# Will this change to a Trainium2 kernel pass its check?

The kernel runs 3 model parts in a row (granite350, mixerl, yuan) on the 8 cores of one Trainium2 chip. It is written with Tile and Bass and kept as a source tree under src/, which a build step joins into one file. The check builds it, runs it in the instruction-level simulator with the race detector on, and compares the outputs with a reference. The source before the change passes.

## The change

~~~diff
--- a/src/common/stream.py
+++ b/src/common/stream.py
@@ -5,8 +5,12 @@
     if ready:
         queue.wait_ge(*ready)
     queue.dma_start(out=dst, in_=src).then_inc(k.load[name], 16)
-def trickle(k, loads, pause):
+def trickle(k, loads, window):
+    counts, shown = {}, []
     for load in loads:
+        if len(shown) >= window:
+            k.nc.sync.wait_ge(*shown[-window])
         issue(k, load)
-        k.nc.sync.nop(cycle_cnt=pause)
+        counts[load[0]] = counts.get(load[0], 0) + 1
+        shown.append((k.load[load[0]], 16 * counts[load[0]]))
 
--- a/src/granite350/ffn.py
+++ b/src/granite350/ffn.py
@@ -46,7 +46,7 @@
 def down(k, t, at, left):
     nc, m = k.nc, k.t
     pe, act, dve, pool = at
-    nc.tensor.wait_ge(k.load["w_d"], 16)
+    nc.tensor.wait_ge(k.load["w_d"], 64)
     nc.tensor.wait_ge(*left["turned", t])
     pair = left["down banks", t] = [None, None]
     for half in range(2):
--- a/src/granite350/front.py
+++ b/src/granite350/front.py
@@ -1,5 +1,6 @@
 from src.common import banks, pe as group
 from src.common.isa import A, BF, F, P
+from src.granite350.plan import SETS
 SLOTS = 3
 def turn(k, t, on_act, at, left):
     nc, m, s = k.nc, k.t, t % SLOTS
@@ -7,7 +8,7 @@
     bank = left["front", t] = banks.take(k, left)
     b, to = k.banks[bank][:].bitcast(BF), m.g_xt[:, s].rearrange("p c n -> p (c n)")
     nc.tensor.wait_ge(*left["ident"])
-    nc.tensor.wait_ge(k.load[f"x{t}"], 16)
+    nc.tensor.wait_ge(k.load[f"x{t}"], 16 * SETS[f"x{t}"])
     group.turn(nc, b, [m.g_x[:, t, c::8] for c in range(8)], m.ident).then_inc(k.pe, 1)
     if not on_act:
         nc.vector.wait_ge(k.pe, pe + 1)
--- a/src/granite350/plan.py
+++ b/src/granite350/plan.py
@@ -7,22 +7,23 @@
     "granite350_w_gate": (None, ALL), "granite350_w_up": (None, ALL), "granite350_w_down": (ALL, None), "granite350_g_m": (ALL,),
 }
 OUT = [(0, 3), (3, 5), (5, 8)]
-SETS = {"w_qkv": 3, "g_a": 1, "cs0": 2, "cs1": 2, "xs": 1, "rows": 8, "w_o": 1, "w_gu": 2, "w_d": 1, **{f"x{t}": 1 for t in range(8)}}
+SETS = {"w_qkv": 3, "g_a": 1, "cs0": 2, "cs1": 2, "xs": 1, "rows": 8, "w_o": 1, "w_gu": 2, "w_d": 4, **{f"x{t}": 1 if t < 4 else 2 for t in range(8)}}
+def sources(k):
+    g = {n[len("granite350_") :]: v for n, v in k.ins.items() if n.startswith("granite350_")}
+    return g, lambda name: g[name].rearrange("(c p) n -> p c n", p=P)
+def tables(k, name, a, b):
+    return [(name, None, k.t.g_cs[:, a:b, i], sources(k)[1](n)[:, a:b]) for i, n in enumerate(("cos", "sin"))]
 def loads(k):
     m = k.t
-    g = {n[len("granite350_") :]: v for n, v in k.ins.items() if n.startswith("granite350_")}
-    rows = lambda name: g[name].rearrange("(c p) n -> p c n", p=P)
+    g, rows = sources(k)
     def x(*tiles):
         return [(f"x{t}", None, m.g_x[:, t], g["x"][t * P : t * P + P]) for t in tiles]
     def row(to, name):
         src = k.ins[name].rearrange("(c p) -> c p", p=P)
         return "rows", None, m.rows[ROWS[to] : ROWS[to] + src.shape[0], :], src
-    def tables(name, a, b):
-        for i, n in enumerate(("cos", "sin")):
-            yield name, None, m.g_cs[:, a:b, i], rows(n)[:, a:b]
     yield from x(0)
     yield "g_a", None, m.g_gain[:], g["g_a"].rearrange("(p c) -> p c", p=P)
-    yield from tables("cs0", 0, 3)
+    yield from tables(k, "cs0", 0, 3)
     for n, a, b in (("w_q", 0, 128), ("w_k", 128, 192), ("w_v", 192, 256)):
         yield "w_qkv", None, m.g_wqkv[:, :, a:b], g[n].rearrange("(p c) n -> p c n", p=P)
     yield from x(1, 2)
@@ -36,7 +37,11 @@
         yield row(to, n)
     own = k.ins["mixerl_g_c0"].rearrange("(c p) -> c p", p=P)[bass.ds(core, 1)]
     yield "rows", None, m.rows[ROWS["g_own"] : ROWS["g_own"] + 1, :], own
-    yield "w_d", None, m.g_wd[:], rows("w_down")
-    yield from tables("cs1", 3, 8)
-    yield from x(4, 5, 6, 7)
+def later(k):
+    m = k.t
+    g, rows = sources(k)
+    out = tables(k, "cs1", 3, 8)
+    for t in range(4, 8):
+        out += [(f"x{t}", None, m.g_x[:, t, a : a + 512], g["x"][t * P : t * P + P, a : a + 512]) for a in (0, 512)]
+    return out + [("w_d", None, m.g_wd[:, c, a : a + 512], rows("w_down")[:, c, a : a + 512]) for c in range(2) for a in (0, 512)]
 
--- a/src/granite350/scales.py
+++ b/src/granite350/scales.py
@@ -1,10 +1,11 @@
 from src.common import rms
 from src.common.isa import F
 from src.granite350.config import EPS
+from src.granite350.plan import SETS
 def squares(k, t, at, left):
     nc, m = k.nc, k.t
     pe, act, dve, pool = at
-    nc.scalar.wait_ge(k.load[f"x{t}"], 16)
+    nc.scalar.wait_ge(k.load[f"x{t}"], 16 * SETS[f"x{t}"])
     nc.scalar.wait_ge(*left["junk"])
     nc.scalar.activation(out=m.g_junk[:], in_=m.g_x[:, t], func=F.Square, scale=2.0**-5, accum_out=m.g_ss[:, t : t + 1]).then_inc(k.act, 1)
     left["squares", t] = left["junk"] = (k.act, act + 1)
--- a/src/schedule.py
+++ b/src/schedule.py
@@ -20,7 +20,7 @@
 def run(k):
     for load in granite_plan.loads(k):
         stream.issue(k, load)
-    stream.trickle(k, mixer_plan.loads(k) + yuan_plan.loads(k), 500)
+    stream.trickle(k, granite_plan.later(k) + mixer_plan.loads(k) + yuan_plan.loads(k), 3)
     left = {"free": tuple((b, (k.pe, 0)) for b in range(8))}
     left["junk"], left["rotation"] = (k.act, 0), (k.dve, 0)
     at = (0, 0, 0, 0)
~~~

## Review

The change paces later loads on the sync queue by waits on load semaphores instead of nops, and moves w_d, cs1 and x4 to x7 into that stream. What do issue and trickle in src/common/stream.py do before the change, and which queue does each load use?

~~~text
$ cat -n src/common/stream.py | sed -n '1,40p'
1	ON_ACT = ("g_a", "cs0")
2	def issue(k, load):
3	    name, ready, dst, src = load
4	    queue = k.nc.scalar if name in ON_ACT else k.nc.sync
5	    if ready:
6	        queue.wait_ge(*ready)
7	    queue.dma_start(out=dst, in_=src).then_inc(k.load[name], 16)
8	def trickle(k, loads, pause):
9	    for load in loads:
10	        issue(k, load)
11	        k.nc.sync.nop(cycle_cnt=pause)
~~~

What does src/schedule.py run, and what order do the loads and the engine programs have there?

~~~text
$ cat -n src/schedule.py | sed -n '1,80p'
1	from src import order, outputs
2	from src.common import consts, stream
3	from src.granite350 import attend, ffn, finish as granite_finish, front, output, plan as granite_plan, prepare, scales
4	from src.mixerl import channels, finish as mixer_finish, norm, plan as mixer_plan, prepare as mixer_prepare, tokens
5	from src.yuan import down, fold, gate, plan as yuan_plan
6	STEPS = {
7	    "consts": consts.emit, "clear": consts.clear, "home": outputs.send, "show": outputs.show,
8	    "prepare": prepare.fold, "others": prepare.others, "squares": scales.squares, "scales": scales.scales,
9	    "turn": front.turn, "project": front.project, "rotate": front.rotate, "split": front.split,
10	    "peak": attend.peak, "row": attend.row, "score": attend.score, "value": attend.value, "norm": attend.norm, "mix": attend.mix,
11	    "send": output.send_mix, "resid": output.residual, "rturn": output.turn,
12	    "gscale": ffn.scales, "gate": ffn.gate, "hid": ffn.hidden, "hturn": ffn.turn, "down": ffn.down, "dsend": ffn.send_parts, "add": granite_finish.add,
13	    "mvec": mixer_prepare.spread, "mstat": norm.stats, "mcenter": norm.center, "mscale": norm.scale, "mup": tokens.up, "mdn": tokens.down,
14	    "mout": tokens.hand_out, "mprep": channels.prepare, "mdev": channels.deviations, "mrow": channels.rows, "mcup": channels.up, "mcor": channels.correct,
15	    "mbias": channels.add_bias, "mcdn": channels.down,
16	    "madd": mixer_finish.add, "mhand": mixer_finish.hand_over,
17	    "diag": fold.diagonals, "fold": fold.fold, "yscale": gate.scales, "yrow": gate.rows, "ygate": gate.gate, "yact": gate.activate, "yhid": gate.hidden,
18	    "ydn": down.down, "yadd": down.add,
19	}
20	def run(k):
21	    for load in granite_plan.loads(k):
22	        stream.issue(k, load)
23	    stream.trickle(k, mixer_plan.loads(k) + yuan_plan.loads(k), 500)
24	    left = {"free": tuple((b, (k.pe, 0)) for b in range(8))}
25	    left["junk"], left["rotation"] = (k.act, 0), (k.dve, 0)
26	    at = (0, 0, 0, 0)
27	    for what, *args in order.ORDER:
28	        at = STEPS[what](k, *args, at, left)
~~~

The diff shows three edited waits on load semaphores. Which lines of src/ touch k.load, SETS, trickle, later or a plan's loads function?

~~~text
$ grep -rnE '\.load\b|SETS|trickle|later\(|loads\(' src
src/main.py:11:        k = kit.open_kit(tc, ins, [*granite_plan.SETS, *mixer_plan.SETS, *yuan_plan.SETS])
src/schedule.py:21:    for load in granite_plan.loads(k):
src/schedule.py:23:    stream.trickle(k, mixer_plan.loads(k) + yuan_plan.loads(k), 500)
src/common/kit.py:7:    k.load = {name: nc.alloc_semaphore(f"load {name}") for name in sets}
src/common/stream.py:7:    queue.dma_start(out=dst, in_=src).then_inc(k.load[name], 16)
src/common/stream.py:8:def trickle(k, loads, pause):
src/granite350/output.py:16:    nc.tensor.wait_ge(k.load["w_o"], 16)
src/granite350/output.py:19:    nc.vector.wait_ge(k.load["xs"], 16)
src/granite350/front.py:10:    nc.tensor.wait_ge(k.load[f"x{t}"], 16)
src/granite350/front.py:33:    nc.gpsimd.wait_ge(k.load["cs0" if t < 3 else "cs1"], 32)
src/granite350/plan.py:10:SETS = {"w_qkv": 3, "g_a": 1, "cs0": 2, "cs1": 2, "xs": 1, "rows": 8, "w_o": 1, "w_gu": 2, "w_d": 1, **{f"x{t}": 1 for t in range(8)}}
src/granite350/plan.py:11:def loads(k):
src/granite350/ffn.py:15:    nc.tensor.wait_ge(k.load["w_gu"], 32)
src/granite350/ffn.py:49:    nc.tensor.wait_ge(k.load["w_d"], 16)
src/granite350/prepare.py:6:    nc.vector.wait_ge(k.load["g_a"], 16)
src/granite350/prepare.py:9:        engine.wait_ge(k.load["w_qkv"], 48)
src/granite350/prepare.py:22:    nc.tensor.wait_ge(k.load["rows"], 128)
src/granite350/scales.py:7:    nc.scalar.wait_ge(k.load[f"x{t}"], 16)
src/mixerl/tokens.py:9:        nc.tensor.wait_ge(k.load["w_tu"], 48)
src/mixerl/tokens.py:28:    nc.tensor.wait_ge(k.load["w_td"], 32)
src/mixerl/plan.py:5:SETS = {"vec": 3, "w_tu": 3, "w_td": 2, "w_up": 8, "w_dn": 8}
src/mixerl/plan.py:6:def loads(k):
src/mixerl/channels.py:8:    nc.tensor.wait_ge(k.load["w_up"], 128)
src/mixerl/channels.py:92:    nc.tensor.wait_ge(k.load["w_dn"], 128)
src/mixerl/prepare.py:5:    nc.tensor.wait_ge(k.load["vec"], 48)
src/yuan/down.py:8:    nc.tensor.wait_ge(k.load["wd"], 384)
src/yuan/plan.py:5:SETS = {**{f"w{c}": 8 for c in range(8)}, "wd": 24}
src/yuan/plan.py:6:def loads(k):
src/yuan/fold.py:20:        engine.wait_ge(k.load[f"w{c}"], 128)
~~~

The grep showed yuan SETS of 8 per w name and 24 for wd. Which ready waits, names and order do the yuan loads carry, and does any wait depend on engine work that needs the loads behind it?

~~~text
$ cat -n src/yuan/plan.py | sed -n '1,50p'
1	from src.common.isa import P
2	from src.yuan.config import BLOCKS, HIDDEN, STAGES
3	ALL = ("core_a", "core_b", "hbm")
4	SPEC = {"yuan_w_gate": (None, ALL), "yuan_w_up": (None, ALL), "yuan_w_down": (ALL, None)}
5	SETS = {**{f"w{c}": 8 for c in range(8)}, "wd": 24}
6	def loads(k):
7	    m = k.t
8	    out = []
9	    for c in range(8):
10	        for half, to, row in ((0, m.y_w[:, c], c * P), (1, m.y_stage[:, c % STAGES], 1024 + c * P)):
11	            for i, n in enumerate(("yuan_w_gate", "yuan_w_up")):
12	                ready = (k.fold, 4 * (c - STAGES) + 2 * i + 2) if half and c >= STAGES else None
13	                for a in (0, HIDDEN // 2):
14	                    out.append((f"w{c}", ready, to[:, i * HIDDEN + a : i * HIDDEN + a + HIDDEN // 2], k.ins[n][row : row + P, a : a + HIDDEN // 2]))
15	    for j, (a, n) in enumerate(BLOCKS):
16	        out += [("wd", None, m.y_wd[0:n, j, b : b + 512], k.ins["yuan_w_down"][a : a + n, b : b + 512]) for b in range(0, 2048, 512)]
17	    return out
~~~

The wait on shown[-window] names a count of 16 times the loads of that name up to and including that one. Which lines of docs tie a wait on a partial count to several DMAs in flight on one semaphore?

~~~text
$ grep -rnE 'SemaphoreRace|partial (count|wait)|semaphore race|(same|one|shared) semaphore|in issue order|complete[s]? (in|out of)' docs
(library or docs, not printed)
~~~

05-dma-engines.md line 152 speaks of two DMAs in flight sharing one semaphore. What does that page say of the partial wait and of a queue's finish order?

~~~text
$ cat -n docs/trainium-docs/engines/05-dma-engines.md | sed -n '140,170p'
(library or docs, not printed)
~~~

05-dma-engines.md line 152 says that, with two transfers in flight on one semaphore, a wait for the first one's count can pass before the first is complete. Which lines of lib/concourse speak of a wait on a pooled or shared DMA semaphore or of the detector's refusal?

~~~text
$ grep -rnE '[Rr]ace detector|race_detector\.(wait|check|on_)|pooled threshold|detect_race|in flight.{0,60}sem' lib/concourse
(library or docs, not printed)
~~~

The yuan loads carry stage waits on k.fold, and the grep on k.load placed a wait for the w loads at src/yuan/fold.py line 20. Which engines raise k.fold, and does fold wait for anything but the w loads that stand ahead on nc.sync?

~~~text
$ cat -n src/yuan/fold.py | sed -n '1,50p'
1	from src.common import banks, columns, pe as group
2	from src.common.isa import A, F
3	from src.yuan.config import HIDDEN, STAGES
4	HALF = HIDDEN // 2
5	def diagonals(k, c, at, left):
6	    nc, m = k.nc, k.t
7	    pe, act, dve, pool = at
8	    nc.gpsimd.wait_ge(*left["columns"])
9	    if "diagonals read" in left:
10	        nc.gpsimd.wait_ge(*left["diagonals read"])
11	    for q in range(2):
12	        nc.gpsimd.tensor_scalar(out=m.y_dg[:, q], in0=m.ident[:], scalar1=columns.col(k, "y_g", 8 * q + c), scalar2=None, op0=A.mult).then_inc(k.pool, 1)
13	    left["diagonals", c] = (k.pool, pool + 2)
14	    return pe, act, dve, pool + 2
15	def fold(k, c, h, on_pe, at, left):
16	    nc, m = k.nc, k.t
17	    pe, act, dve, pool = at
18	    for engine in (nc.tensor,) if on_pe else (nc.scalar, nc.vector):
19	        engine.wait_ge(*left["diagonals", c] if on_pe else left["columns"])
20	        engine.wait_ge(k.load[f"w{c}"], 128)
21	    for i in range(2):
22	        n, a = 4 * c + 2 * h + i, h * HIDDEN + i * HALF
23	        w, second, part = m.y_w[:, c, a : a + HALF], m.y_stage[:, c % STAGES, a : a + HALF], m.y_fold[:, i]
24	        if on_pe:
25	            bank = banks.take(k, left)
26	            b = k.banks[bank][:, 0:HALF]
27	            group.product(nc, b, [(m.y_dg[:, 0], w), (m.y_dg[:, 1], second)]).then_inc(k.pe, 1)
28	            pe += 1
29	            engine, copy = (nc.scalar, nc.scalar.copy) if i == 0 else (nc.vector, nc.vector.tensor_copy)
30	            engine.wait_ge(k.pe, pe)
31	            if n > 0:
32	                engine.wait_ge(k.fold, n)
33	            copy(w, b).then_inc(k.fold, 1)
34	            banks.give(left, bank, (k.fold, n + 1))
35	            left["diagonals read"] = (k.pe, pe)
36	        else:
37	            if n > 1:
38	                nc.scalar.wait_ge(k.fold, n - 1)
39	            nc.scalar.activation(out=part, in_=w, func=F.Copy, scale=columns.col(k, "y_g", c)).then_inc(k.act, 1)
40	            act += 1
41	            nc.vector.wait_ge(k.act, act)
42	            if n > 0:
43	                nc.vector.wait_ge(k.fold, n)
44	            nc.vector.scalar_tensor_tensor(out=w, in0=second, scalar=columns.col(k, "y_g", 8 + c), in1=part, op0=A.mult, op1=A.add).then_inc(k.fold, 1)
45	    return pe, act, dve, pool
~~~

The order of steps decides whether fold stands behind squares of x4 to x7 on its engines. What order does src/order.py give for squares, turn, down and fold?

~~~text
$ grep -rnE . src/order.py
1:ORDER = [
2:    ("consts",), ("turn", 0, 0), ("squares", 0), ("scales", 0), ("clear", 0), ("clear", 1), ("clear", 2), ("prepare",), ("turn", 1, 1), ("clear", 3),
3:    ("project", 0), ("squares", 1), ("turn", 2, 0), ("scales", 1), ("squares", 2), ("project", 1), ("rotate", 0), ("squares", 3), ("scales", 2),
4:    ("project", 2), ("rotate", 1), ("split", 0), ("scales", 3), ("split", 1), ("rotate", 2), ("peak", 0, 0), ("split", 2), ("row", 0), ("peak", 1, 0),
5:    ("turn", 3, 1), ("score", 0, 0), ("row", 1), ("peak", 2, 0), ("peak", 2, 1), ("others",), ("value", 0, 0), ("score", 1, 0), ("norm", 0),
6:    ("row", 2), ("mix", 0), ("value", 1, 0), ("score", 2, 0), ("norm", 1), ("send", 0), ("score", 2, 1), ("mix", 1), ("value", 2, 0), ("value", 2, 1),
7:    ("project", 3), ("norm", 2), ("send", 1), ("squares", 4), ("mix", 2), ("rotate", 3), ("turn", 4, 0), ("split", 3), ("scales", 4), ("turn", 5, 1),
8:    ("send", 2), ("resid", 0), ("project", 4), ("rturn", 0), ("resid", 1), ("mvec",), ("rotate", 4), ("rturn", 1), ("squares", 5), ("turn", 6, 0),
9:    ("resid", 2), ("scales", 5), ("peak", 3, 0), ("project", 5), ("rturn", 2), ("rotate", 5), ("gate", 0), ("squares", 6), ("scales", 6),
10:    ("gscale", 0), ("split", 4), ("gscale", 1), ("gate", 1), ("hid", 0), ("split", 5), ("gscale", 2), ("hturn", 0), ("gate", 2), ("hid", 1),
11:    ("squares", 7), ("down", 0), ("hid", 2), ("scales", 7), ("hturn", 1), ("project", 6), ("dsend", 0), ("down", 1), ("rotate", 6), ("hturn", 2),
12:    ("down", 2), ("dsend", 1), ("split", 6), ("turn", 7, 1), ("dsend", 2), ("peak", 3, 1), ("add", 0), ("project", 7), ("row", 3), ("rotate", 7),
13:    ("peak", 4, 0), ("add", 1), ("split", 7), ("mstat", 0), ("mstat", 1), ("score", 3, 0), ("peak", 4, 1), ("mprep", 0), ("mprep", 1), ("add", 2),
14:    ("mstat", 2), ("fold", 0, 0, 0), ("value", 3, 0), ("score", 3, 1), ("mprep", 2), ("home", 0), ("mcenter", 0), ("value", 3, 1), ("mcenter", 1),
15:    ("mscale", 0), ("mprep", 3), ("mscale", 1), ("norm", 3), ("fold", 0, 1, 0), ("mup", 0), ("diag", 1), ("mup", 1), ("mcenter", 2), ("mix", 3),
16:    ("peak", 4, 2), ("mscale", 2), ("peak", 4, 3), ("send", 3), ("fold", 1, 0, 1), ("mup", 2), ("row", 4), ("peak", 5, 0), ("peak", 5, 1), ("mdn",),
17:    ("score", 4, 0), ("score", 4, 1), ("score", 4, 2), ("value", 4, 0), ("resid", 3), ("value", 4, 1), ("value", 4, 2), ("norm", 4), ("mout",),
18:    ("peak", 5, 2), ("peak", 5, 3), ("rturn", 3), ("mix", 4), ("fold", 1, 1, 1), ("send", 4), ("diag", 2), ("row", 5), ("peak", 6, 0), ("peak", 6, 1),
19:    ("score", 5, 0), ("score", 5, 1), ("score", 5, 2), ("peak", 6, 2), ("value", 5, 0), ("peak", 6, 3), ("value", 5, 1), ("fold", 2, 0, 1),
20:    ("value", 5, 2), ("row", 6), ("gscale", 3), ("norm", 5), ("peak", 7, 0), ("gate", 3), ("fold", 2, 1, 0), ("mdev",), ("mix", 5), ("score", 6, 0),
21:    ("mcup", 0), ("hid", 3), ("send", 5), ("fold", 3, 0, 0), ("mcup", 1), ("mrow",), ("mbias",), ("mcup", 2), ("fold", 3, 1, 0), ("diag", 4),
22:    ("mcor", 0), ("mcor", 1), ("mcup", 3), ("hturn", 3), ("value", 6, 0), ("mcor", 2), ("peak", 7, 1), ("mcor", 3), ("down", 3), ("mcdn", 0),
23:    ("dsend", 3), ("mcdn", 1), ("mcdn", 2), ("resid", 4), ("resid", 5), ("score", 6, 1), ("madd", 0), ("add", 3), ("mhand", 0), ("rturn", 4),
24:    ("rturn", 5), ("value", 6, 1), ("score", 6, 2), ("madd", 1), ("score", 6, 3), ("peak", 7, 2), ("mhand", 1), ("value", 6, 2), ("value", 6, 3),
25:    ("norm", 6), ("peak", 7, 3), ("fold", 4, 0, 1), ("mix", 6), ("madd", 2), ("send", 6), ("row", 7), ("gscale", 4), ("gscale", 5), ("fold", 4, 1, 1),
26:    ("gate", 4), ("hid", 4), ("fold", 5, 0, 0), ("gate", 5), ("fold", 5, 1, 0), ("diag", 6), ("hturn", 4), ("hid", 5), ("score", 7, 0),
27:    ("score", 7, 1), ("down", 4), ("dsend", 4), ("resid", 6), ("hturn", 5), ("value", 7, 0), ("value", 7, 1), ("score", 7, 2), ("score", 7, 3),
28:    ("down", 5), ("rturn", 6), ("value", 7, 2), ("dsend", 5), ("value", 7, 3), ("norm", 7), ("fold", 6, 0, 1), ("mix", 7), ("send", 7), ("yscale",),
29:    ("add", 4), ("fold", 6, 1, 0), ("diag", 7), ("home", 1), ("gscale", 6), ("fold", 7, 0, 1), ("gate", 6), ("fold", 7, 1, 0), ("hid", 6),
30:    ("ygate", 0), ("yrow",), ("ygate", 1), ("yact", 0), ("yact", 1), ("yhid", 0), ("ygate", 2), ("yact", 2), ("yhid", 1), ("ygate", 3), ("yact", 3),
31:    ("yhid", 2), ("ygate", 4), ("yact", 4), ("yhid", 3), ("ygate", 5), ("yact", 5), ("yhid", 4), ("yhid", 5), ("hturn", 6), ("ydn", 0, 0),
32:    ("ydn", 0, 1), ("ydn", 1, 0), ("yadd", 0, 0), ("ydn", 1, 1), ("yadd", 0, 1), ("add", 5), ("down", 6), ("yadd", 1, 0), ("dsend", 6), ("resid", 7),
33:    ("rturn", 7), ("yadd", 1, 1), ("add", 6), ("gate", 7), ("gscale", 7), ("hid", 7), ("hturn", 7), ("down", 7), ("dsend", 7), ("add", 7),
34:    ("home", 2), ("show", 0), ("show", 1), ("show", 2), ("show", 3), ("show", 4),
35:]
~~~

fold.py raises k.fold on ACT and DVE after the w loads ahead on nc.sync, and order.py puts squares 7 before fold 4, so no wait cycle shows. Which lib lines tie a count raised by several transfers to a race report?

~~~text
$ grep -rnE 'SemaphoreRace|(counts?|increments?|waits?|threshold)[^.]{0,80}(race (report|detector)|detector (reports|refuses|flags|raises))|(race )?detector[^.]{0,100}(increment|semaphore|threshold|wait)' lib/concourse
(library or docs, not printed)
~~~

The grep pointed to integration.py line 438. What does it say the race detector rejects?

~~~text
$ cat -n lib/concourse/kernels/custom_comms/integration.py | sed -n '425,450p'
(library or docs, not printed)
~~~

Which lines of 05-dma-engines.md speak of the order in which transfers of one queue or ring finish?

~~~text
$ grep -rnE 'same (queue|ring)|one (queue|ring)|FIFO|in order|out of order' docs/trainium-docs/engines/05-dma-engines.md
(library or docs, not printed)
~~~

05-dma-engines.md lines 425 to 427 say that one queue gives later transfers no guarantee over earlier writes. On these lines the first pacing wait, cs1 at 16 with both cs1 transfers in flight, is the open ambiguity. Does the detector report it?

## Verdict

1. The change moves cs1, x4 to x7 and w_d into trickle, splits x4 to x7 and w_d, and replaces the nops with waits on the load issued three places earlier.
2. Readers: the waits listed above at front.py line 10 and scales.py line 7 rise to 32 on x4 to x7, the one at ffn.py line 49 rises to 64, and the one at front.py line 33 keeps 32. These are full counts, so the data reads stay guarded.
3. Queue: fold.py needs w loads that stand ahead of each fold-gated load, order.py puts squares 7 before fold 4, and the pacing waits name loads already issued. No wait cycle was found.
4. Heaviest risk: the old trickle waited on no load count. The new order is cs1, cs1, x4, x4. Before the second x4, nc.sync waits for cs1 at 16 while both cs1 loads, 16 each, are in flight. 05-dma-engines.md line 152 says that with two DMAs in flight on one semaphore such a wait can pass before the first is complete, since increments from the second count too; line 425 says that within one queue of one DMA engine a later descriptor's completion leaves open whether an earlier one's write is done. The same holds within w_d and the yuan names. The detector's own rule was not read; it likely reports a SemaphoreRace at the first such wait.

Forecast: semaphore race.

## The check

~~~text
tile_stack_granite350_mixerl_yuan.py: 38 modules, 1263 lines
E   concourse.bass_interp.WorkerRaceCondition: Worker process crashed during simulation: 1 (exit code 1), 2 (exit code 1), 3 (exit code 1), 4 (exit code 1), 5 (exit code 1), 6 (exit code 1), 7 (exit code 1), 8 (exit code 1)
E   Worker 1 raised bass_rust.SemaphoreRace: SP (I-229) waits for semaphore $108 load cs1 >= 16, which can be met by SP (I-225) (incremented it to 16) and also by SP (I-226) (incremented it to 32): on hardware the wait may pass after either.
E   (The other workers' errors are in this exception's `raised`, and on stderr.)
1 failed
~~~

## Finding the cause

The check named SP I-229 waiting for cs1 at 16, met by I-225 and I-226, so the pacing count is ambiguous. How does the changed trickle stand in src/common/stream.py, line by line?

~~~text
$ cat -n src/common/stream.py | sed -n '1,20p'
1	ON_ACT = ("g_a", "cs0")
2	def issue(k, load):
3	    name, ready, dst, src = load
4	    queue = k.nc.scalar if name in ON_ACT else k.nc.sync
5	    if ready:
6	        queue.wait_ge(*ready)
7	    queue.dma_start(out=dst, in_=src).then_inc(k.load[name], 16)
8	def trickle(k, loads, window):
9	    counts, shown = {}, []
10	    for load in loads:
11	        if len(shown) >= window:
12	            k.nc.sync.wait_ge(*shown[-window])
13	        issue(k, load)
14	        counts[load[0]] = counts.get(load[0], 0) + 1
15	        shown.append((k.load[load[0]], 16 * counts[load[0]]))
~~~

The summary printed one worker's report in full. Which reports by the other workers does check.log hold, and does any name a semaphore other than load cs1?

~~~text
$ grep -rnE 'SemaphoreRace|RaceCondition|raised|Deadlock|deadlock' check.log
29:bass_rust.SemaphoreRace: SP (I-229) waits for semaphore $108 load cs1 >= 16, which can be met by SP (I-225) (incremented it to 16) and also by SP (I-226) (incremented it to 32): on hardware the wait may pass after either.
43:bass_rust.SemaphoreRace: SP (I-229) waits for semaphore $108 load cs1 >= 16, which can be met by SP (I-225) (incremented it to 16) and also by SP (I-226) (incremented it to 32): on hardware the wait may pass after either.
57:bass_rust.SemaphoreRace: SP (I-229) waits for semaphore $108 load cs1 >= 16, which can be met by SP (I-225) (incremented it to 16) and also by SP (I-226) (incremented it to 32): on hardware the wait may pass after either.
71:bass_rust.SemaphoreRace: SP (I-229) waits for semaphore $108 load cs1 >= 16, which can be met by SP (I-225) (incremented it to 16) and also by SP (I-226) (incremented it to 32): on hardware the wait may pass after either.
85:bass_rust.SemaphoreRace: SP (I-229) waits for semaphore $108 load cs1 >= 16, which can be met by SP (I-225) (incremented it to 16) and also by SP (I-226) (incremented it to 32): on hardware the wait may pass after either.
99:bass_rust.SemaphoreRace: SP (I-229) waits for semaphore $108 load cs1 >= 16, which can be met by SP (I-225) (incremented it to 16) and also by SP (I-226) (incremented it to 32): on hardware the wait may pass after either.
113:bass_rust.SemaphoreRace: SP (I-229) waits for semaphore $108 load cs1 >= 16, which can be met by SP (I-225) (incremented it to 16) and also by SP (I-226) (incremented it to 32): on hardware the wait may pass after either.
127:bass_rust.SemaphoreRace: SP (I-229) waits for semaphore $108 load cs1 >= 16, which can be met by SP (I-225) (incremented it to 16) and also by SP (I-226) (incremented it to 32): on hardware the wait may pass after either.
141:E   concourse.bass_interp.WorkerRaceCondition: Worker process crashed during simulation: 1 (exit code 1), 2 (exit code 1), 3 (exit code 1), 4 (exit code 1), 5 (exit code 1), 6 (exit code 1), 7 (exit code 1), 8 (exit code 1)
142:E   Worker 1 raised bass_rust.SemaphoreRace: SP (I-229) waits for semaphore $108 load cs1 >= 16, which can be met by SP (I-225) (incremented it to 16) and also by SP (I-226) (incremented it to 32): on hardware the wait may pass after either.
143:E   (The other workers' errors are in this exception's `raised`, and on stderr.)
~~~

The log shows the same report for cs1 from all eight workers, with no other semaphore named, and trickle stands as in the diff. Does a pacing wait on every load issued so far under the oldest outstanding name clear the report?

The report names SP I-229, a wait on load cs1 for 16, which I-225 and I-226 can both meet. In src/common/stream.py line 12 waits for shown[-window], whose count from line 15 is 16 times the loads of that name up to that one. With window 3 the list begins cs1, cs1, x4, so before the fourth load the wait asks for 16 while two cs1 loads of 16 each are in flight. Either can supply it. The change set this off by replacing the nop with this wait. The same pattern would follow wherever neighbours share a name, such as w_d, w_up, w_dn, w0 to w7 and wd. A wait for 16 times all loads of the name issued so far has one meaning.

~~~diff
--- a/src/common/stream.py
+++ b/src/common/stream.py
@@ -6,11 +6,13 @@
         queue.wait_ge(*ready)
     queue.dma_start(out=dst, in_=src).then_inc(k.load[name], 16)
 def trickle(k, loads, window):
-    counts, shown = {}, []
+    counts, flying = {}, []
     for load in loads:
-        if len(shown) >= window:
-            k.nc.sync.wait_ge(*shown[-window])
+        if len(flying) >= window:
+            old = flying[0]
+            k.nc.sync.wait_ge(k.load[old], 16 * counts[old])
+            flying = [name for name in flying if name != old]
         issue(k, load)
         counts[load[0]] = counts.get(load[0], 0) + 1
-        shown.append((k.load[load[0]], 16 * counts[load[0]]))
+        flying.append(load[0])
 
~~~

The kernel likely passes. Each pacing wait asks for every increment issued so far under its name, so no smaller set of that name's loads can meet it; at most three paced loads stay in flight, and the readers keep their full counts of 32 and 64. Each fold-gated load still has its needed loads ahead.

~~~text
tile_stack_granite350_mixerl_yuan.py: 38 modules, 1265 lines
Relative error of output 0 in the simulator: 1.579e-03
Relative error of output 1 in the simulator: 3.446e-03
Relative error of output 2 in the simulator: 4.530e-03
1 passed
~~~

The fix was run again with one part left out at a time (lines of the changed kernel):
- src/common/stream.py:9: needed; without it: E   UnboundLocalError: cannot access local variable 'flying' where it is not associated with a value
- src/common/stream.py:11: needed; without it: E   NameError: name 'shown' is not defined
- src/common/stream.py:15: needed; without it: E   NameError: name 'shown' is not defined

## Why

In the changed src/common/stream.py, trickle waited on nc.sync for the count of the load issued three places earlier. Its list began cs1, cs1, x4, so the first such wait asked for load cs1 >= 16 after both cs1 loads, each adding 16, had been issued. The run ended in a SemaphoreRace: the wait of SP I-229 could be met by I-225 and also by I-226. The patch made that first wait ask for 32, both cs1 loads, and the kernel passed. The failing run named cs1 alone, so it does not show whether other names would have been reported; the left-out parts ended in Python name errors and isolate nothing further.

In these runs a pacing wait for one of two issued cs1 loads failed, while pacing waits for all loads issued so far under a name held.

Read before the verdict: src/common/stream.py:1-40, src/schedule.py:1-80, src/yuan/plan.py:1-50, docs/trainium-docs/engines/05-dma-engines.md:140-170, src/yuan/fold.py:1-50, lib/concourse/kernels/custom_comms/integration.py:425-450.
